# Will this change to a Trainium2 kernel pass its check?

The kernel runs 3 model parts in a row (wan, longf, mobilellm) on the 8 cores of one Trainium2 chip. It is written with Tile and Bass and kept as a source tree under src/, which a build step joins into one file. The check builds it, runs it in the instruction-level simulator with the race detector on, and compares the outputs with a reference. The source before the change passes.

## The change

~~~diff
--- a/src/common/exchange.py
+++ b/src/common/exchange.py
@@ -29,7 +29,7 @@
 class Net:
     def __init__(self, tc):
         self.tc, self.nc, self.open, self.shared = tc, tc.nc, {}, {}
-        self.lines, self.turn, self.pairs = 0, 0, [[], []]
+        self.lines, self.turn, self.pairs, self.owed = 0, 0, [[], []], []
     def _peer(self, arm, rank, to, n):
         p = get_cc_xor_peer_info(arm.logical, rank ^ to, node_id_4=arm.node_id_4)
         return dict(pid=p.peer_pid, routing_id=p.peer_routing_id, dma_engine_mask=_mask(p.peer_dma_mask, n))
@@ -70,7 +70,10 @@
             engine.clobber_nop([engine.lower_ap(d if _is_ap(d) else d[:]) for d in t.dsts])
             engine.nop().then_inc(here, 1)
         t.dsts = []
+    def owe(self, name):
+        self.owed.append(name)
     def retire(self, engine, *names):
+        names, self.owed = [*self.owed, *names], []
         ts = [self.open.pop(name) for name in names]
         srcs, gone = [s for t in ts for s in t.srcs], self.local(f"gone_{engine.engine.name}")
         with self.tc.tile_critical(done={(gone, 1): srcs}):
--- a/src/common/order.py
+++ b/src/common/order.py
@@ -12,9 +12,11 @@
         for _ in range(n or 0):
             next(stage, None)
 def pipeline(n, *steps):
-    for i in range(n + max(skew for skew, _ in steps)):
-        for skew, work in steps:
-            if 0 <= i - skew < n:
-                work(i - skew)
+    for i in range(n + max(step[0] for step in steps if step)):
+        for step in steps:
+            if step is None:
+                yield
+            elif 0 <= i - step[0] < n:
+                step[1](i - step[0])
         yield
 
--- a/src/common/residual.py
+++ b/src/common/residual.py
@@ -9,10 +9,9 @@
         net.land(t, ctx.nc.vector)
         add(c, part, recv)
     for c in range(chunks + 1 + lag):
-        ps = product(c) if c < chunks else None
         if late is not None:
             send(c - 1, late)
-        late = ps
+        late = product(c) if c < chunks else None
         if c > lag:
             join(c - lag - 1)
         if c == chunks + lag:
--- a/src/common/softmax.py
+++ b/src/common/softmax.py
@@ -15,12 +15,14 @@
     nc = ctx.nc
     nc.vector.reciprocal(st[:, 3:4], st[:, 2:3])
     nc.vector.tensor_scalar(p, p, st[:, 3:4], None, op0=ALU.mult)
-def flip(ctx, ring, p, blocks, out, copy):
+def transposes(ctx, ring, p, blocks):
     nc, m, n = ctx.nc, p.shape[0], blocks[0][1]
     ps = ctx.banks.take(ring, (128, len(blocks), m), BF16)
     for b, (a, _) in enumerate(blocks):
         nc.tensor.transpose(ps[:n, b, :], p[:, a:a + n], ctx.consts.ident[:m, :m])
-    copy(out, ps[:n, :, :])
+    return ps[:n, :, :]
+def flip(ctx, ring, p, blocks, out, copy):
+    copy(out, transposes(ctx, ring, p, blocks))
 def masked_scores(ctx, ps, q, keys, mask):
     nc, m = ctx.nc, ps.shape[0]
     for k, at, n in keys:
--- a/src/wan/attention.py
+++ b/src/wan/attention.py
@@ -1,13 +1,13 @@
 from src.common.matmul import accumulate
 from src.common.order import pipeline
-from src.common.softmax import divide, exponents, flip
+from src.common.softmax import divide, exponents, transposes
 from src.common.types import F32
 from src.common.vectors import wide
 from src.wan.config import HEADS, T
 S, TR, AV = (4, 6), (3,), (2,)
 def attend(ctx, keys, values, mix):
     nc, a, vec = ctx.nc, ctx.arena, ctx.vecs["wan"]
-    q, rq, ps, p, pT, st, out = a["qT"], a["rq"], {}, {}, {}, {}, {}
+    q, rq, ps, p, flipped, pT, st, out = a["qT"], a["rq"], {}, {}, {}, {}, {}, {}
     def scores(u):
         t, i = divmod(u, HEADS)
         ps[u] = ctx.banks.take(S, (128, 1024), F32)
@@ -19,8 +19,10 @@
         exponents(ctx, ps[u][:], p[u][:], st[u], rq[:, t:t + 1])
     def turn(u):
         divide(ctx, p[u][:], st[u])
+        flipped[u] = transposes(ctx, TR, p[u][:], [(128 * b, 128) for b in range(8)])
+    def copy(u):
         pT[u] = a.next("pT")
-        flip(ctx, TR, p[u][:], [(128 * b, 128) for b in range(8)], pT[u][:], nc.vector.tensor_copy if u % 3 == 2 else nc.scalar.copy)
+        (nc.vector.tensor_copy if u % 3 == 2 else nc.scalar.copy)(pT[u][:], flipped[u])
     def sums(u):
         t, i = divmod(u, HEADS)
         g, j = divmod(i, 4)
@@ -32,5 +34,5 @@
         if i in (3, 5):
             g, n = i // 4, i % 4 + 1
             nc.vector.tensor_add(mix[t][:, 4 * g:4 * g + n, :], out[g][:, 0:n, :], wide(vec.col("b_v", 4 * g, n), 128))
-    yield from pipeline(2 * HEADS, (0, scores), (1, weights), (2, turn), (4, keep), (3, sums))
+    yield from pipeline(2 * HEADS, (4, keep), (3, copy), (0, scores), (1, weights), (3, sums), None, (2, turn))
 
--- a/src/wan/layer.py
+++ b/src/wan/layer.py
@@ -26,8 +26,6 @@
     for t in range(2):
         ln1.residual(ctx, t, res[t])
         yield
-    start.source_products(ctx)
-    yield
 def keys(ctx, fetch_more):
     a, nc, vec = ctx.arena, ctx.nc, ctx.vecs["early"]
     sq, sums = a.next("sq"), []
@@ -40,10 +38,8 @@
     t = proj.post_key_sums(ctx, "kstat", sq, "kstat", "kstat_in")
     ctx.stream.hold(ctx.net, t)
     ctx.stream.ahead(2)
-    start.memory_rows(ctx)
+    start.more_vectors(ctx)
     start.source_vectors(ctx)
-    ctx.stream.ahead(3)
-    start.more_vectors(ctx)
     fetch_more()
     yield
     rk = a.next("rk")
@@ -71,14 +67,18 @@
     yield
 def source_positions(ctx):
     yield from start.memory(ctx)
+    start.source_products(ctx)
+    yield
     yield from source.project(ctx)
     ctx.source_sent = source.send(ctx)
+    yield
 def before_out(ctx):
     yield from mod.land(ctx, 24, ctx.nc.tensor)
     mod.biases(ctx)
     yield
+def source_norm(ctx):
     yield from source.finish(ctx, ctx.source_sent)
-    ctx.net.retire(ctx.nc.vector, "source")
+    ctx.net.owe("source")
     yield
 def run(ctx, clear_first, fetch_more, prepare, half_done):
     a, net, nc = ctx.arena, ctx.net, ctx.nc
@@ -88,27 +88,28 @@
     k, v, small = keys(ctx, fetch_more), values(ctx, clear_first), after_keys(ctx, res)
     play((k, 1), (small, 1), (k, HEADS + 1), (small, 1), (v, 2), (k, None), (v, None), (small, 1), (queries(ctx), None), (small, None))
     ctx.stream.hold(net, ctx.arrivals[-1])
-    drain(mod.own_part(ctx, ["w_mod_b.0", "w_mod_b.1"]), source_positions(ctx))
     ctx.vecs["wan"].turn(TURN)
     proj.query_scale(ctx, "q", ctx.q_sums, a["qstat"], a["qstat_in"], a["rq"])
-    pieces = before_out(ctx)
+    own, pieces, gate, keep = mod.own_part(ctx, ["w_mod_b.0", "w_mod_b.1"]), source_positions(ctx), before_out(ctx), source_norm(ctx)
     for t in ctx.arrivals[:3]:
         net.land(t, nc.tensor)
     k_tiles = [a["k_own"], *ctx.k_in]
     v_rows = [v[:, t, :] for v in (a["v_own"], *ctx.v_in) for t in range(2)]
     mix, xb, cq, stat, stat_in, rc = ([a.next(n) for _ in range(2)] for n in ("mixT", "x1", "cqT", "cstat", "cstat_in", "rc"))
     look = attention.attend(ctx, k_tiles, v_rows, mix)
-    out = [reduce.attention_out(ctx, t, "w_o", mix[t], xb[t], "in_o", half_res=res[t], scale=2, bias_row=0) for t in range(2)]
+    out = [reduce.attention_out(ctx, t, (0, 1), "w_o", mix[t], xb[t], "in_o", half_res=res[t], scale=2, bias_row=0) for t in range(2)]
     query = [cross.queries(ctx, t, xb[t], cq[t], stat[t], stat_in[t]) for t in range(2)]
-    play((look, 3))
+    play((look, 6))
     for t in ctx.arrivals[3:]:
         net.land(t, nc.tensor)
-    play((look, 1), (pieces, 1), (look, 1), (pieces, 1), (look, 1), (pieces, 1), (look, 3), (pieces, 1), (look, 1), (pieces, None), (out[0], 1), (look, 1), (out[0], 1), (look, 1), (out[0], 1), (look, 1), (out[0], 1), (look, 1),
-         (out[0], 1), (look, 1), (out[0], 1), (look, None), (out[0], 1), (query[0], 1))
+    for beside in ([], [(own, 2)], [(own, None), (pieces, 1)], [(pieces, 1)], [(pieces, 2)], [(pieces, 3)], [(pieces, 2)], [(gate, 1), (pieces, 1)],
+                   [(gate, None), (pieces, None)], [(out[0], 1)], [(out[0], 1), (keep, 1)], [(out[0], 1), (keep, 1)], [(out[0], 1), (keep, None)]):
+        play((look, 1), *beside, (look, 1))
+    play((out[0], None), (query[0], 1))
     net.retire(nc.tensor, "k_near", "k_far", "k_hop", "v_near", "v_far", "v_hop")
     mix2, xb2 = [a.next("mixT") for _ in range(2)], [a.next("x2") for _ in range(2)]
     seek = [cross.attend(ctx, t, cq[t], stat[t], stat_in[t], rc[t], mix2[t]) for t in range(2)]
-    out2 = [reduce.attention_out(ctx, t, "w_co", mix2[t], xb2[t], "in_co", res=xb[t], bias_row=2) for t in range(2)]
+    out2 = [reduce.attention_out(ctx, t, (0, 1), "w_co", mix2[t], xb2[t], "in_co", res=xb[t], bias_row=2) for t in range(2)]
     h2 = [a.next("h2T") for _ in range(2)]
     norm = [ffn.norm(ctx, xb2[t], h2[t]) for t in range(2)]
     play((query[0], 1), (out[1], 1), (query[0], 2), (out[1], 1), (query[0], 1), (out[1], 1), (seek[0], 1), (out[1], 1), (seek[0], 3),
--- a/src/wan/mod.py
+++ b/src/wan/mod.py
@@ -35,13 +35,13 @@
 def land(ctx, at, engine):
     nc, a, (n, rows, t) = ctx.nc, ctx.arena, ctx.mod_sent
     ctx.net.land(t, engine)
-    ps = ctx.banks.take((0,), (128, RANKS * n), F32)
+    ps = ctx.banks.take((0, 1), (128, RANKS * n), F32)
     nc.tensor.transpose(ps[:], rows[0:RANKS * n], ctx.consts.exact[:RANKS * n, :RANKS * n])
     yield
     nc.vector.tensor_add(a["mods"][:, at:at + RANKS * n], ps[:], ctx.vecs["b_mod"].col("b_mod", at, RANKS * n))
     i = 0 if at == 0 else 1
     nc.vector.tensor_scalar(a["mod_plus"][:, i, :], mod(ctx, 3 * i + 1, 0, KT), 1.0, None, op0=ALU.add)
-    ctx.net.retire(nc.vector, f"mod{n}")
+    ctx.net.owe(f"mod{n}")
     yield
 def biases(ctx):
     nc, a, vec = ctx.nc, ctx.arena, ctx.vecs["wan"]
--- a/src/wan/plan.py
+++ b/src/wan/plan.py
@@ -11,17 +11,17 @@
         Buf("b_vrows", (72, 128), BF16, s, s), Buf("b_vcols", (128, 72), F32, s, "w_att"),
         Buf("e_vrows", (24, 128), BF16, s, "w_mod"), Buf("e_vcols", (128, 24), F32, s, "w_q"),
         Buf("w_vrows", (96, 128), BF16, s, "w_mem"), Buf("w_vcols", (128, 96), F32, s, "w_down"),
-        Buf("s_vrows", (8, 128), BF16, s, "w_mem"), Buf("s_vcols", (128, 8), F32, s, "w_mem"),
-        Buf("bg", (128, 12), F32, s, "w_q"), Buf("gg", (128, 2), F32, s, "w_mem"), Buf("bg_source", (128, 2), F32, s, "w_mem"),
+        Buf("s_vrows", (8, 128), BF16, s, "w_att"), Buf("s_vcols", (128, 8), F32, s, "w_att"),
+        Buf("bg", (128, 12), F32, s, "w_q"), Buf("gg", (128, 2), F32, s, "w_att"), Buf("bg_source", (128, 2), F32, s, "w_att"),
         Buf("mod_own", (128, 6), F32, s, "w_att", copies=2), Buf("mod_rows", (6, 128), F32, s, "w_att", copies=2),
         Buf("mods_rows", (48, 128), F32, s, "w_att", copies=2), Buf("mods", (128, 72), F32, s, "w_down"),
         Buf("mod_plus", (128, 2, KT), F32, s, "w_up"), Buf("mod_bias", (128, 3, KT), F32, s, "w_down"),
         *(Buf(f"x_rows{t}", (128, 1536), BF16, s, "w_q") for t in range(2)), Buf("hello", (1, 8), F32, s, "m_out", copies=2), Buf("n_rows", (128, 2, 1536), BF16, s, "w_mod"),
         Buf("bn", (128, 2, 3, 6), F32, s, s), Buf("mv", (128, 2, 2), F32, s, s),
         Buf("nT", (128, 2, KT, 128), BF16, s, "w_mod"),
-        Buf("mem_rows", (128, 2, 1536), BF16, s, "w_mem"), Buf("memT", (128, KT, MEM), BF16, "w_q", "w_mem"),
+        Buf("memT", (128, KT, MEM), BF16, "w_att", "w_att"),
         Buf("ck_part", (128, 2, MEM), BF16, "w_mem", "w_att"), Buf("cv_part", (128, 2, 192), BF16, "w_mem", "w_att"),
-        Buf("ck_sq", (128, 2, MEM), BF16, "w_mem", "w_mem"), Buf("ck_sum", (1, MEM), F32, "w_mem", "w_att"), Buf("ck_sums", (8, MEM), F32, s, "w_att"),
+        Buf("ck_sq", (128, 2, MEM), BF16, "w_att", "w_att"), Buf("ck_sum", (1, MEM), F32, "w_mem", "w_att"), Buf("ck_sums", (8, MEM), F32, s, "w_att"),
         Buf("x0h", (128, KT, 128), BF16, s, "w_cross", copies=2), Buf("x2h", (128, 2, KT, 128), BF16, "w_up", "l_in"),
         Buf("hT", (128, 2, KT, 128), BF16, "w_mod", "w_q"),
         Buf("cs_rows", (128, 2, 2, 64), BF16, s, "w_kv"), Buf("cs_twice", (128, 2, 2, 128), BF16, s, "w_kv"),
@@ -44,7 +44,7 @@
         Buf("in_o", (128, 4, 128), BF16, "w_q", "w_cross", copies=6),
         Buf("in_co", (128, 4, 128), BF16, "w_att", "w_up", copies=6),
         Buf("in_down", (128, 4, 128), BF16, "w_ln2", "l_qkv", copies=6),
-        Buf("cqT", (128, 6, 128), BF16, "w_att", "w_ln2", copies=2), Buf("csq", (128, 6, 128), BF16, "w_att", "w_cross", copies=1),
+        Buf("cqT", (128, 6, 128), BF16, "w_cross", "w_ln2", copies=2), Buf("csq", (128, 6, 128), BF16, "w_cross", "w_cross", copies=1),
         Buf("cstat", (128, 1), F32, s, "w_down", copies=2), Buf("cstat_in", (128, 1), F32, s, "w_down", copies=2),
         Buf("rc", (128, 1), F32, s, "w_down", copies=2),
         Buf("mean", (128, 128), F32, "w_ln2", "w_up", copies=2), Buf("rstd", (128, 128), F32, "w_ln2", "w_up", copies=2),
@@ -64,6 +64,7 @@
     for c in range(2):
         at = bass.ds(rank * 768 + 3072 + 384 * c, 384)
         out.append(Load(f"w_mod_b.{c}", ((0, 128, (12, 384)), None, tall(ins["wan_w_mod"], at))))
+    out.append(Load("w_mem", ((0, 128, (2, 1536)), None, ins["wan_mem"].rearrange("(t p) d -> p t d", p=128))))
     out.append(Load("w_ckv", ((0, 128, (12, 192)), None, tall(ins["wan_w_ck"], slice(0, 192))),
                     ((12 * 192, 128, (12, 192)), None, tall(ins["wan_w_cv"], slice(0, 192)))))
     for w in ("w_o", "w_cq", "w_co"):
--- a/src/wan/proj.py
+++ b/src/wan/proj.py
@@ -41,7 +41,7 @@
     nc, a = ctx.nc, ctx.arena
     ctx.net.land(t, nc.vector)
     nc.vector.tensor_add(out[:], a[stat][:], a[stat_in][:])
-    ctx.net.retire(nc.vector, name)
+    ctx.net.owe(name)
     rsqrt(ctx, out[:], out[:], D, EPS)
 def row_sums(ctx, ring, name, sq, stat, stat_in, tokens):
     nc = ctx.nc
@@ -54,7 +54,7 @@
     nc = ctx.nc
     ctx.net.land(t, nc.vector)
     nc.vector.tensor_add(out[:], stat[:], stat_in[:])
-    ctx.net.retire(nc.vector, name)
+    ctx.net.owe(name)
     rsqrt(ctx, out[:], out[:], D, EPS, factor=SCALE)
 def values(ctx, weight, src, out):
     nc = ctx.nc
--- a/src/wan/reduce.py
+++ b/src/wan/reduce.py
@@ -2,11 +2,10 @@
 from src.common.residual import share_and_add
 from src.common.types import ACT, F32
 from src.wan.mod import mod
-ACC = (0, 1)
-def attention_out(ctx, t, weight, mix, xb, recv, half_res=None, res=None, scale=None, bias_row=0):
+def attention_out(ctx, t, ring, weight, mix, xb, recv, half_res=None, res=None, scale=None, bias_row=0):
     nc, bias = ctx.nc, ctx.arena["mod_bias"]
     def product(c):
-        ps = ctx.banks.take(ACC, (128, 4, 128), F32)
+        ps = ctx.banks.take(ring, (128, 4, 128), F32)
         for j in range(4):
             m = 4 * c + j
             w, at = ctx.stream.get(f"{weight}.{m // 6}", shape=(6, 768)), 128 * (m % 6)
--- a/src/wan/source.py
+++ b/src/wan/source.py
@@ -3,26 +3,40 @@
 from src.common.norms import rsqrt
 from src.common.types import ACT, F32
 from src.wan.config import D, EPS, KT, MEM
-ACC = (0, 1, 2, 3)
+ACC = (0, 1)
 COLS = 192
 def project(ctx):
     nc, a, vec = ctx.nc, ctx.arena, ctx.vecs["source"]
     mem, ck, cv, sq = a["memT"], a["ck_part"], a["cv_part"], a["ck_sq"]
     wk, wv = ctx.stream.get("w_ckv", shape=(12, COLS)), ctx.stream.get("w_ckv", 12 * COLS, shape=(12, COLS))
-    for j, n in enumerate((128, 64)):
+    sizes = (128, 64)
+    def key_product(j, n):
         ps = ctx.banks.take(ACC, (128, MEM), F32)
         accumulate(nc, ps[:n], [(wk[:, k, 128 * j:128 * j + n], mem[:, k, :]) for k in range(KT)])
+        return ps
+    def keep_keys(j, n, ps):
         nc.scalar.activation(ck[:n, j, :], ps[:n], ACT.Identity, bias=a["bg_source"][:n, j:j + 1], scale=a["gg"][:n, j:j + 1])
         nc.scalar.activation(sq[:n, j, :], ps[:n], ACT.Square, bias=vec.col("b_ck", j)[:n])
-        yield
-    ps = ctx.banks.take(ACC, (1, MEM), F32)
-    accumulate(nc, ps[:], [(ctx.consts.ones[:n, 0:1], sq[:n, j, :]) for j, n in enumerate((128, 64))])
-    nc.vector.tensor_copy(a["ck_sum"][:], ps[:])
-    for t in range(2):
+    def value_product(t):
         ps = ctx.banks.take(ACC, (128, COLS), F32)
         accumulate(nc, ps[:], [(mem[:, k, 128 * t:128 * t + 128], wv[:, k, :]) for k in range(KT)])
-        nc.scalar.copy(cv[:, t, :], ps[:])
-        yield
+        return ps
+    ps = key_product(0, 128)
+    yield
+    keep_keys(0, 128, ps)
+    ps = key_product(1, 64)
+    yield
+    keep_keys(1, 64, ps)
+    ps = value_product(0)
+    yield
+    nc.scalar.copy(cv[:, 0, :], ps[:])
+    ps = value_product(1)
+    yield
+    nc.scalar.copy(cv[:, 1, :], ps[:])
+    ps = ctx.banks.take(ACC, (1, MEM), F32)
+    accumulate(nc, ps[:], [(ctx.consts.ones[:n, 0:1], sq[:n, j, :]) for j, n in enumerate(sizes)])
+    yield
+    nc.vector.tensor_copy(a["ck_sum"][:], ps[:])
 def send(ctx):
     a = ctx.arena
     ck, cv, sums = a["ck"], a["cv"], a["ck_sums"]
--- a/src/wan/start.py
+++ b/src/wan/start.py
@@ -1,12 +1,13 @@
 from src.common.fetch import fetch
+from src.common.softmax import transposes
 from src.common.transpose import rows_to_cols
 from src.common.vectors import Vectors
 from src.wan.config import KT
-RING = (4, 5, 6, 7)
+RING, BESIDE = (4, 5, 6, 7), (0, 1)
 def tokens(ctx):
     for t in range(2):
         x = ctx.arena[f"x_rows{t}"]
-        fetch(ctx, ctx.nc.sync, f"x{t}", [(x[:], ctx.ins["wan_x"][128 * t:128 * t + 128, :])], [x])
+        fetch(ctx, ctx.nc.scalar, f"x{t}", [(x[:], ctx.ins["wan_x"][128 * t:128 * t + 128, :])], [x])
 def inputs(ctx):
     nc, a, ins = ctx.nc, ctx.arena, ctx.ins
     fetch(ctx, nc.scalar, "cond", [(a["cond_rows"][:], ins["wan_cond"].rearrange("o (t p) -> (o t) p", p=128))], [a["cond_rows"]])
@@ -26,7 +27,7 @@
     ctx.nc.vector.tensor_mul(ctx.arena["bg"][:, 0:12], v.col("b_q", 0, 12), v.col("g_qn", 0, 12))
 def source_products(ctx):
     nc, a, v = ctx.nc, ctx.arena, ctx.vecs["source"]
-    v.turn(RING)
+    v.turn(BESIDE)
     nc.vector.tensor_mul(a["gg"][:], v.col("g_ckn", 0, 2), v.col("g_cqn", 0, 2))
     nc.vector.tensor_mul(a["bg_source"][:], v.col("b_ck", 0, 2), a["gg"][:])
 def rotary(ctx):
@@ -39,13 +40,14 @@
         out = a[("cosT", "sinT")[i]]
         for t in range(2):
             rows_to_cols(ctx, RING, twice[:, i, t, :], 1, lambda k0, n, ps: nc.vector.tensor_copy(out[:, 128 * t:128 * t + 128], ps[:, 0, :]))
-def memory_rows(ctx):
-    rows = ctx.arena["mem_rows"]
-    fetch(ctx, ctx.nc.sync, "mem", [(rows[:], ctx.ins["wan_mem"].rearrange("(t p) d -> p t d", p=128))], [rows])
 def memory(ctx):
-    nc, a = ctx.nc, ctx.arena
-    for t in range(2):
-        cols = a["memT"][:, :, 128 * t:128 * t + 128]
-        rows_to_cols(ctx, RING, a["mem_rows"][:, t], KT, lambda k0, n, ps: nc.scalar.copy(cols[:, k0:k0 + n, :], ps[:, :, :]), 6)
+    nc, rows, late = ctx.nc, ctx.stream.get("w_mem", shape=(2, 1536)), None
+    for u in range(5):
+        if late:
+            nc.scalar.copy(*late)
+        if u < 4:
+            t, part = divmod(u, 2)
+            cols = ctx.arena["memT"][:, 6 * part:6 * part + 6, 128 * t:128 * t + 128]
+            late = cols, transposes(ctx, BESIDE, rows[:, t, 768 * part:768 * part + 768], [(128 * k, 128) for k in range(6)])
         yield
 
~~~

## Review

The change moves retire calls into an owed list, reorders the attention pipeline and moves memory rows into a streamed load. Which files does src/ hold, so that the exchange and the arena can be located?

~~~text
$ wc -l src/*
     1 src/NAME
   206 src/build.py
    69 src/common/arena.py
    41 src/common/consts.py
    15 src/common/context.py
   109 src/common/exchange.py
     5 src/common/fetch.py
     6 src/common/matmul.py
    36 src/common/norms.py
    19 src/common/order.py
    11 src/common/pipeline.py
     7 src/common/rank0.py
    20 src/common/residual.py
    28 src/common/softmax.py
    52 src/common/stream.py
     9 src/common/tables.py
     9 src/common/transpose.py
     6 src/common/types.py
    28 src/common/vectors.py
    39 src/longf/attention.py
    17 src/longf/config.py
    21 src/longf/handover.py
    38 src/longf/layer.py
    17 src/longf/output.py
    36 src/longf/plan.py
    42 src/longf/qkv.py
    24 src/longf/start.py
    57 src/longf/sublayer.py
    11 src/main.py
    38 src/mobilellm/attention.py
    16 src/mobilellm/config.py
    44 src/mobilellm/handover.py
    53 src/mobilellm/layer.py
    45 src/mobilellm/plan.py
    60 src/mobilellm/qkv.py
    24 src/mobilellm/start.py
    97 src/mobilellm/sublayer.py
    52 src/schedule.py
    35 src/wan/attention.py
    22 src/wan/config.py
    74 src/wan/cross.py
    78 src/wan/ffn.py
   126 src/wan/layer.py
    26 src/wan/ln1.py
    53 src/wan/mod.py
    19 src/wan/output.py
    82 src/wan/plan.py
    67 src/wan/proj.py
    25 src/wan/reduce.py
    52 src/wan/source.py
    50 src/wan/start.py
  2117 total
~~~

The listing shows src/common/exchange.py with 109 lines and arena.py with 69. The change defers Net.retire through a new owed list. What do open, land and retire do with names and semaphores in exchange.py?

~~~text
$ cat -n src/common/exchange.py | sed -n '1,80p'
1	from dataclasses import dataclass
2	from concourse.replica_groups import get_cc_xor_peer_info
3	N_ARMS = 128
4	RANKS = 8
5	@dataclass
6	class Send:
7	    to: int
8	    out: object
9	    src: object
10	    engines: int = 16
11	    def count(self, rank):
12	        return min(self.engines, 16 if (self.to ^ rank) < 4 else 8)
13	@dataclass
14	class Line:
15	    recv: object
16	    sent: object
17	    arrived: int = 0
18	    left: int = 0
19	@dataclass
20	class Transfer:
21	    line: Line
22	    arrive: int
23	    leave: int
24	    dsts: list
25	    srcs: list
26	def _mask(full, n):
27	    bits = [b for b in range(16) if full >> b & 1][:n]
28	    return sum(1 << b for b in bits)
29	class Net:
30	    def __init__(self, tc):
31	        self.tc, self.nc, self.open, self.shared = tc, tc.nc, {}, {}
32	        self.lines, self.turn, self.pairs = 0, 0, [[], []]
33	    def _peer(self, arm, rank, to, n):
34	        p = get_cc_xor_peer_info(arm.logical, rank ^ to, node_id_4=arm.node_id_4)
35	        return dict(pid=p.peer_pid, routing_id=p.peer_routing_id, dma_engine_mask=_mask(p.peer_dma_mask, n))
36	    def local(self, name):
37	        if name not in self.shared:
38	            self.shared[name] = self.tc.alloc_semaphore("net_" + name)
39	        return self.shared[name]
40	    def line(self, name):
41	        self.lines += 1
42	        return Line(*(self.tc.alloc_semaphore(f"{name}{self.lines}_{end}", fresh=True) for end in ("recv", "sent")))
43	    def post(self, name, table, dsts, srcs, after=None, line=None):
44	        nc = self.nc
45	        sends = {r: table(r) for r in range(RANKS)}
46	        arrive = {r: sum(s.count(q) for q in sends for s in sends[q] if s.to == r) for r in range(RANKS)}
47	        leave = {r: sum(s.count(r) for s in sends[r]) for r in range(RANKS)}
48	        line = line or self.line(name)
49	        all_in, all_out = max(arrive.values()), max(leave.values())
50	        line.arrived, line.left = line.arrived + all_in, line.left + all_out
51	        t = Transfer(line, line.arrived, line.left, dsts, srcs)
52	        posted = self.local("posted")
53	        with self.tc.tile_critical(done={(posted, 1): srcs + dsts}):
54	            if after is not None:
55	                nc.gpsimd.wait_ge(after.line.recv, after.arrive)
56	            for arm in nc.gpsimd.switch_core_id(n=N_ARMS):
57	                r = arm.logical % RANKS
58	                for s in sends[r]:
59	                    nc.gpsimd.remote_dma(s.out, s.src, remote_sem=line.recv, local_sem=line.sent, **self._peer(arm, r, s.to, s.count(r)))
60	                for sem, short in ((line.recv, all_in - arrive[r]), (line.sent, all_out - leave[r])):
61	                    if short:
62	                        nc.gpsimd.sem_inc(sem, short)
63	            nc.gpsimd.nop().then_inc(posted, 1)
64	        self.open[name] = t
65	        return t
66	    def land(self, t, engine):
67	        here = self.local(f"here_{engine.engine.name}")
68	        with self.tc.tile_critical(done={(here, 1): t.dsts}):
69	            engine.wait_ge(t.line.recv, t.arrive)
70	            engine.clobber_nop([engine.lower_ap(d if _is_ap(d) else d[:]) for d in t.dsts])
71	            engine.nop().then_inc(here, 1)
72	        t.dsts = []
73	    def retire(self, engine, *names):
74	        ts = [self.open.pop(name) for name in names]
75	        srcs, gone = [s for t in ts for s in t.srcs], self.local(f"gone_{engine.engine.name}")
76	        with self.tc.tile_critical(done={(gone, 1): srcs}):
77	            for t in ts:
78	                engine.wait_ge(t.line.sent, t.leave)
79	            engine.clobber_nop([engine.lower_ap(s if _is_ap(s) else s[:]) for s in srcs])
80	            engine.nop().then_inc(gone, 1)
~~~

Net.open holds a transfer until retire at lines 73 to 80 waits on line.sent and clobbers the sources on the given engine; the plan change moves several buffers to other lifetimes. How does src/common/arena.py place a buffer?

~~~text
$ cat -n src/common/arena.py | sed -n '1,69p'
1	from dataclasses import dataclass
2	from concourse import mybir
3	BANK = 2048
4	LIMIT = 212_800
5	@dataclass(frozen=True)
6	class Buf:
7	    name: str
8	    shape: tuple
9	    dtype: object
10	    first: str
11	    last: str
12	    copies: int = 1
13	    @property
14	    def slot_bytes(self):
15	        n = 1
16	        for d in self.shape[1:]:
17	            n *= d
18	        return -(-n * mybir.dt.size(self.dtype) // 32) * 32
19	    @property
20	    def bytes(self):
21	        return self.slot_bytes * self.copies
22	def place(bufs, stages):
23	    at = {s: i for i, s in enumerate(stages)}
24	    span = {b.name: (at[b.first], at[b.last]) for b in bufs}
25	    long = lambda b: 1 + span[b.name][1] - span[b.name][0]
26	    for key in (lambda b: -b.bytes * long(b), lambda b: -b.bytes * long(b) ** 2, lambda b: -b.bytes * long(b) ** 0.5,
27	                lambda b: (-long(b), -b.bytes), lambda b: -b.bytes, lambda b: (span[b.name][0], -b.bytes)):
28	        placed, lost = _lowest(sorted(bufs, key=key), span)
29	        if not lost:
30	            return placed
31	    raise AssertionError(f"SBUF plan: no room for {lost}")
32	def _lowest(bufs, span):
33	    placed = {}
34	    for b in bufs:
35	        lo, hi = span[b.name]
36	        assert lo <= hi, b.name
37	        taken = sorted((placed[o.name], placed[o.name] + o.bytes) for o in bufs
38	                       if o.name in placed and span[o.name][0] <= hi and lo <= span[o.name][1])
39	        off = 0
40	        for a, z in taken:
41	            if off + b.bytes <= a:
42	                break
43	            off = max(off, z)
44	        if off + b.bytes > LIMIT:
45	            return placed, b.name
46	        placed[b.name] = off
47	    return placed, None
48	class Arena:
49	    def __init__(self, pool, bufs, stages):
50	        self.pool, self.bufs = pool, {b.name: b for b in bufs}
51	        assert len(self.bufs) == len(bufs), "two buffers of one name"
52	        self.offsets, self.made, self.turn = place(bufs, stages), {}, {}
53	    def __getitem__(self, name):
54	        if name not in self.made:
55	            self.made[name] = self.next(name)
56	        return self.made[name]
57	    def next(self, name):
58	        b = self.bufs[name]
59	        turn = self.turn[name] = self.turn.get(name, -1) + 1
60	        off = self.offsets[name] + b.slot_bytes * (turn % b.copies)
61	        return self.pool.tile(list(b.shape), b.dtype, name=f"{name}_{turn}", offset=off)
62	class Banks:
63	    def __init__(self, pool):
64	        self.pool, self.turn, self.count = pool, {}, 0
65	    def take(self, ring, shape, dtype):
66	        turn = self.turn[ring] = self.turn.get(ring, -1) + 1
67	        self.count += 1
68	        bank = ring[turn % len(ring)]
69	        return self.pool.tile(list(shape), dtype, name=f"ps{self.count}", offset=bank * BANK)
~~~

The plan change renames lifetimes from w_mem to w_att and moves memory rows into a load. What lifetimes does src/wan/plan.py give before the change?

~~~text
$ cat -n src/wan/plan.py | sed -n '1,80p'
1	from concourse import bass
2	from src.common.arena import Buf
3	from src.common.stream import Load, tall
4	from src.common.types import BF16, F32
5	from src.wan.config import FF_OWN, KT, MEM, T, UP_TILES
6	STAGES = ["w_start", "w_mod", "w_kv", "w_q", "w_mem", "w_att", "w_cross", "w_ln2", "w_up", "w_down", "w_out"]
7	def bufs():
8	    s = "w_start"
9	    return [
10	        Buf("cond_rows", (12, 128), BF16, s, s), Buf("condT", (128, 12), BF16, s, "w_att"),
11	        Buf("b_vrows", (72, 128), BF16, s, s), Buf("b_vcols", (128, 72), F32, s, "w_att"),
12	        Buf("e_vrows", (24, 128), BF16, s, "w_mod"), Buf("e_vcols", (128, 24), F32, s, "w_q"),
13	        Buf("w_vrows", (96, 128), BF16, s, "w_mem"), Buf("w_vcols", (128, 96), F32, s, "w_down"),
14	        Buf("s_vrows", (8, 128), BF16, s, "w_mem"), Buf("s_vcols", (128, 8), F32, s, "w_mem"),
15	        Buf("bg", (128, 12), F32, s, "w_q"), Buf("gg", (128, 2), F32, s, "w_mem"), Buf("bg_source", (128, 2), F32, s, "w_mem"),
16	        Buf("mod_own", (128, 6), F32, s, "w_att", copies=2), Buf("mod_rows", (6, 128), F32, s, "w_att", copies=2),
17	        Buf("mods_rows", (48, 128), F32, s, "w_att", copies=2), Buf("mods", (128, 72), F32, s, "w_down"),
18	        Buf("mod_plus", (128, 2, KT), F32, s, "w_up"), Buf("mod_bias", (128, 3, KT), F32, s, "w_down"),
19	        *(Buf(f"x_rows{t}", (128, 1536), BF16, s, "w_q") for t in range(2)), Buf("hello", (1, 8), F32, s, "m_out", copies=2), Buf("n_rows", (128, 2, 1536), BF16, s, "w_mod"),
20	        Buf("bn", (128, 2, 3, 6), F32, s, s), Buf("mv", (128, 2, 2), F32, s, s),
21	        Buf("nT", (128, 2, KT, 128), BF16, s, "w_mod"),
22	        Buf("mem_rows", (128, 2, 1536), BF16, s, "w_mem"), Buf("memT", (128, KT, MEM), BF16, "w_q", "w_mem"),
23	        Buf("ck_part", (128, 2, MEM), BF16, "w_mem", "w_att"), Buf("cv_part", (128, 2, 192), BF16, "w_mem", "w_att"),
24	        Buf("ck_sq", (128, 2, MEM), BF16, "w_mem", "w_mem"), Buf("ck_sum", (1, MEM), F32, "w_mem", "w_att"), Buf("ck_sums", (8, MEM), F32, s, "w_att"),
25	        Buf("x0h", (128, KT, 128), BF16, s, "w_cross", copies=2), Buf("x2h", (128, 2, KT, 128), BF16, "w_up", "l_in"),
26	        Buf("hT", (128, 2, KT, 128), BF16, "w_mod", "w_q"),
27	        Buf("cs_rows", (128, 2, 2, 64), BF16, s, "w_kv"), Buf("cs_twice", (128, 2, 2, 128), BF16, s, "w_kv"),
28	        Buf("cosT", (128, T), F32, s, "w_q"), Buf("sinT", (128, T), F32, s, "w_q"),
29	        Buf("xg", (128, 2, T), BF16, "w_kv", "w_q", copies=3), Buf("sq", (128, 6, T), BF16, "w_kv", "w_q"),
30	        Buf("t1", (128, 2, T), F32, "w_kv", "w_q", copies=2), Buf("t3", (128, 2, T), F32, "w_kv", "w_kv", copies=3),
31	        Buf("kstat", (128, T), F32, "w_kv", "w_q"), Buf("kstat_in", (128, T), F32, s, "w_kv"),
32	        Buf("rk", (128, T), F32, "w_kv", "w_att", copies=2),
33	        Buf("qstat", (128, 2), F32, s, "w_down"), Buf("qstat_in", (128, 2), F32, s, "w_down"), Buf("rq", (128, 2), F32, s, "w_down"),
34	        Buf("ck", (128, 6, MEM), BF16, s, "w_ln2"), Buf("cv", (128, 2, 768), BF16, s, "w_ln2"),
35	        Buf("k_own", (128, 6, T), BF16, "w_kv", "w_att"), Buf("k_in", (128, 6, T), BF16, s, "w_att", copies=3),
36	        Buf("v_own", (128, 2, 768), BF16, "w_kv", "w_att"), Buf("v_in", (128, 2, 768), BF16, s, "w_att", copies=3),
37	        Buf("qT", (128, 6, T), BF16, "w_q", "w_att"),
38	        Buf("p", (128, 1024), BF16, "w_att", "w_ln2", copies=3),
39	        Buf("pT", (128, 8, 128), BF16, "w_att", "w_ln2", copies=2),
40	        Buf("st", (128, 8), F32, s, "w_down", copies=6),
41	        Buf("mixT", (128, 6, 128), BF16, "w_att", "w_up", copies=2),
42	        Buf("x1", (128, KT, 128), BF16, "w_att", "w_ln2", copies=2), Buf("x2", (128, KT, 128), BF16, "w_cross", "w_up", copies=2),
43	        Buf("part", (128, 4, 128), BF16, "w_att", "l_qkv", copies=6),
44	        Buf("in_o", (128, 4, 128), BF16, "w_q", "w_cross", copies=6),
45	        Buf("in_co", (128, 4, 128), BF16, "w_att", "w_up", copies=6),
46	        Buf("in_down", (128, 4, 128), BF16, "w_ln2", "l_qkv", copies=6),
47	        Buf("cqT", (128, 6, 128), BF16, "w_att", "w_ln2", copies=2), Buf("csq", (128, 6, 128), BF16, "w_att", "w_cross", copies=1),
48	        Buf("cstat", (128, 1), F32, s, "w_down", copies=2), Buf("cstat_in", (128, 1), F32, s, "w_down", copies=2),
49	        Buf("rc", (128, 1), F32, s, "w_down", copies=2),
50	        Buf("mean", (128, 128), F32, "w_ln2", "w_up", copies=2), Buf("rstd", (128, 128), F32, "w_ln2", "w_up", copies=2),
51	        Buf("sq2", (128, KT, 128), BF16, "w_ln2", "w_up"),
52	        Buf("h2T", (128, KT, 128), BF16, "w_ln2", "w_up", copies=2),
53	        Buf("hid", (128, UP_TILES, T), BF16, "w_up", "w_down"),
54	        Buf("x3T", (128, KT, T), BF16, "w_down", "l_qkv"), Buf("x3b", (128, 8, 6, 32), BF16, "w_down", "l_att"),
55	        Buf("y_rows", (128, 2, 1536), BF16, "w_out", "m_out"),
56	    ]
57	def loads(ins, rank):
58	    out = [Load("w_mod_a", ((0, 128, (12, 384)), None, tall(ins["wan_w_mod"], bass.ds(rank * 384, 384))))]
59	    def tall12(w, c, n=384):
60	        out.append(Load(f"{w}.{c}", ((0, 128, (12, n)), None, tall(ins["wan_" + w], slice(384 * c, 384 * c + n)))))
61	    for w in ("w_k", "w_v", "w_q"):
62	        for c in range(2):
63	            tall12(w, c)
64	    for c in range(2):
65	        at = bass.ds(rank * 768 + 3072 + 384 * c, 384)
66	        out.append(Load(f"w_mod_b.{c}", ((0, 128, (12, 384)), None, tall(ins["wan_w_mod"], at))))
67	    out.append(Load("w_ckv", ((0, 128, (12, 192)), None, tall(ins["wan_w_ck"], slice(0, 192))),
68	                    ((12 * 192, 128, (12, 192)), None, tall(ins["wan_w_cv"], slice(0, 192)))))
69	    for w in ("w_o", "w_cq", "w_co"):
70	        for c in range(2):
71	            if w == "w_cq":
72	                tall12(w, c)
73	            else:
74	                out.append(Load(f"{w}.{c}", ((0, 128, (6, 768)), None, tall(ins["wan_" + w], slice(768 * c, 768 * c + 768)))))
75	    for c in range(6):
76	        tall12("w_up", c, min(384, FF_OWN - 384 * c))
77	    down = ins["wan_w_down"]
78	    for c in range(6):
79	        cols = slice(256 * c, 256 * c + 256)
80	        out.append(Load(f"w_down.{c}", ((0, 128, (17, 256)), None, tall(down[0:17 * 128, :], cols)),
~~~

Open hazard: kstat ends at w_q in plan.py line 31, yet its retire is now owed until a later retire. When does share_and_add in src/common/residual.py retire?

~~~text
$ cat -n src/common/residual.py | sed -n '1,20p'
1	def share_and_add(ctx, name, part_buf, recv_buf, chunks, product, finish, add, lag=3):
2	    net, lines, sent, late = ctx.net, ctx.net.pair_lines(chunks), [], None
3	    def send(c, ps):
4	        part, recv = ctx.arena.next(part_buf), ctx.arena.next(recv_buf)
5	        finish(c, part, ps)
6	        sent.append((part, recv, net.swap(f"{name}.{c}", recv, part, lines[c])))
7	    def join(c):
8	        part, recv, t = sent[c]
9	        net.land(t, ctx.nc.vector)
10	        add(c, part, recv)
11	    for c in range(chunks + 1 + lag):
12	        ps = product(c) if c < chunks else None
13	        if late is not None:
14	            send(c - 1, late)
15	        late = ps
16	        if c > lag:
17	            join(c - lag - 1)
18	        if c == chunks + lag:
19	            net.retire(ctx.nc.vector, *(f"{name}.{i}" for i in range(chunks)))
20	        yield
~~~

share_and_add line 19 retires on nc.vector in the last of chunks + 1 + lag steps, so under the change the owed names join there or at another retire. A late kstat retire could block a w_mem or w_att tile lying on kstat. Which plans, stages and fixed buffers does src/schedule.py combine into one arena?

~~~text
$ cat -n src/schedule.py | sed -n '1,52p'
1	from src.common import consts
2	from src.common.arena import Arena, Banks
3	from src.common.context import Ctx
4	from src.common.exchange import Net
5	from src.common.order import chain
6	from src.common.rank0 import store
7	from src.common.stream import Stream, ring_bufs
8	from src.common.tables import Tables
9	from src.common.types import BF16
10	from src.longf import handover as longf_handover
11	from src.longf import layer as longf
12	from src.longf import output as longf_output
13	from src.longf import plan as longf_plan
14	from src.longf import qkv as longf_qkv
15	from src.longf import start as longf_start
16	from src.mobilellm import handover as mobilellm_handover
17	from src.mobilellm import layer as mobilellm
18	from src.mobilellm import plan as mobilellm_plan
19	from src.mobilellm import start as mobilellm_start
20	from src.wan import layer as wan
21	from src.wan import output as wan_output
22	from src.wan import plan as wan_plan
23	from src.wan import start as wan_start
24	def run(tc, ins, outs, sbuf, psum):
25	    nc = tc.nc
26	    stages = wan_plan.STAGES + longf_plan.STAGES + mobilellm_plan.STAGES
27	    arena = Arena(sbuf, [*ring_bufs(stages, "w_cross"), *consts.bufs(stages), *wan_plan.bufs(), *longf_plan.bufs(stages[0]), *mobilellm_plan.bufs(stages[0])], stages)
28	    ctx = Ctx(nc, tc, ins, outs, arena, Banks(psum))
29	    ctx.net, ctx.tables = Net(tc), Tables(nc)
30	    holds = [nc.dram_tensor(f"y{i}_hold", shape, BF16) for i, shape in enumerate(([1024, 1536], [640, 768]))]
31	    with tc.manual_schedule():
32	        wan_start.tokens(ctx)
33	        ctx.rank = nc.partition_id()
34	        ctx.stream = Stream(tc, arena, wan_plan.loads(ins, ctx.rank) + longf_plan.loads(ins) + mobilellm_plan.loads(ins), "w_up.4")
35	        ctx.consts = consts.Consts(ctx)
36	        handed = []
37	        rest = wan.run(ctx, lambda c: (longf_qkv.halo_buffers(c), mobilellm.clear_first(c)), lambda: (longf_start.fetches(ctx), mobilellm_start.fetches(ctx)),
38	                chain(longf.prepare(ctx), mobilellm.prepare(ctx)), lambda: handed.append(longf_handover.send(ctx)))
39	        mobilellm.clear_shares(ctx)
40	        longf.run(ctx, handed[0], chain(rest, wan_output.rows(ctx)), lambda: handed.append(mobilellm_handover.send_columns(ctx)))
41	        longf_output.rows(ctx)
42	        rows = mobilellm_handover.send_rows(ctx)
43	        h = mobilellm_handover.columns(ctx, handed[1])
44	        held = wan_output.send(ctx, holds[0]), longf_output.send(ctx, holds[1])
45	        def stores():
46	            ctx.stream.ahead(99)
47	            for i, t in enumerate(held):
48	                ctx.net.land(t, nc.sync)
49	                store(ctx, outs[i][:, :], holds[i][:, :])
50	        mobilellm.run(ctx, h, rows, stores)
51	        mobilellm.store_rows(ctx)
52	    ctx.net.retire(nc.sync, *list(ctx.net.open))
~~~

schedule.py line 31 uses manual_schedule, and line 27 places ring, consts and three plans in one arena, so kstat's offset follows from all of them. Which buffers, with which sizes and lifetimes, does src/mobilellm/plan.py add?

~~~text
$ cat -n src/mobilellm/plan.py | sed -n '1,45p'
1	from src.common.arena import Buf
2	from src.common.stream import Load, tall
3	from src.common.types import BF16, F32
4	from src.mobilellm.config import D, FF_TILES, HEADS, KEYS, KT, KV_WIDTH, SEEN, T
5	STAGES = ["m_in", "m_qkv", "m_att", "m_o", "m_norm", "m_ff", "m_down", "m_out"]
6	def bufs(start):
7	    return [
8	        Buf("m_vrows", (18, 128), BF16, start, "w_up"), Buf("m_vcols", (128, 18), F32, "w_up", "m_norm"),
9	        Buf("m_edge", (128, 3), F32, start, "w_up"), Buf("m_mask", (128, KEYS), BF16, "w_up", "m_att"),
10	        Buf("m_cs", (128, 2, 32), BF16, start, "m_qkv"),
11	        Buf("l_yb", (128, 5, 6, 32), BF16, "l_down", "m_att"),
12	        Buf("m_in", (128, 4, 6, 32), BF16, "w_kv", "m_in"), Buf("m_rows", (128, SEEN), BF16, "w_kv", "m_o"),
13	        Buf("m_sq", (128, 4, 6, 32), BF16, "m_in", "m_in"), Buf("m_rstd", (128, T), F32, "m_in", "m_in"),
14	        Buf("m_u", (128, 6, T), BF16, "m_in", "m_in"), Buf("m_hT", (128, KT, T), BF16, "m_in", "m_ff"),
15	        Buf("m_t1", (128, 12, 64), F32, "m_qkv", "m_qkv"), Buf("m_t2", (128, 12, 64), F32, "m_qkv", "m_qkv"),
16	        Buf("m_qk", (128, 12, 64), BF16, "m_qkv", "m_qkv"),
17	        Buf("m_q", (128, HEADS, T), BF16, "w_up", "m_att"),
18	        Buf("m_kv", (128, KV_WIDTH), BF16, "w_up", "m_att"), Buf("m_kv_in", (128, KV_WIDTH), BF16, start, "m_att", copies=3),
19	        Buf("m_p", (128, KEYS), BF16, "m_att", "m_att", copies=3), Buf("m_pT", (128, 4, 3, T), BF16, "m_att", "m_att", copies=2),
20	        Buf("m_st", (128, 4), F32, start, "m_out", copies=6),
21	        Buf("m_mix", (128, 5, T), BF16, "m_att", "m_o"),
22	        Buf("m_part", (128, 1, 384), BF16, "m_o", "m_down", copies=3),
23	        Buf("m_in_o", (128, 1, 384), BF16, "l_down", "m_o", copies=3), Buf("m_in_d", (128, 1, 384), BF16, "m_o", "m_down", copies=3),
24	        Buf("m_x1", (128, D), F32, "m_o", "m_out"), Buf("m_n", (128, D), BF16, "m_o", "m_norm"),
25	        Buf("m_ss", (128, 5), F32, start, "m_out"),
26	        Buf("m_gate", (128, 4, T), BF16, "m_ff", "m_ff", copies=2), Buf("m_hid", (128, FF_TILES, T), BF16, "m_ff", "m_down"),
27	        Buf("m_y", (128, D), BF16, "m_down", "m_out"), Buf("m_hold", (128, 4, 384), BF16, "m_qkv", "m_out", copies=2), Buf("m_both", (128, 2, 4, 384), BF16, "w_out", "m_out"),
28	        Buf("m_share", (128, 384), BF16, "m_down", "m_out"),
29	    ]
30	def loads(ins):
31	    w = {n: ins["mobilellm_w_" + n] for n in ("q", "k", "v", "o", "gate", "up", "down")}
32	    b = (0, 128, (9, 448))
33	    out = [
34	        Load("m_q", ((0, 128, (9, 512)), None, tall(w["q"], slice(0, 512)))),
35	        Load("m_qkv", (b, slice(0, 64), tall(w["q"], slice(512, 576))), (b, slice(64, 256), tall(w["k"], slice(0, 192))),
36	             (b, slice(256, 448), tall(w["v"], slice(0, 192)))),
37	        Load("m_o", ((0, 128, (4, D)), None, tall(w["o"][0:512, :], slice(0, D)))),
38	        Load("m_o_last", ((0, 64, (D,)), None, w["o"][512:576, :])),
39	    ]
40	    for c in range(3):
41	        for n in ("gate", "up"):
42	            out.append(Load(f"m_{n}.{c}", ((0, 128, (9, 512)), None, tall(w[n], slice(512 * c, 512 * c + 512)))))
43	    for c in range(3):
44	        out.append(Load(f"m_down.{c}", ((0, 128, (12, 384)), None, tall(w["down"], slice(384 * c, 384 * c + 384)))))
45	    return out
~~~

mobilellm's plan lines are now to be joined with the wan plan for kstat's placement. Which buffers, with which sizes and lifetimes, does src/longf/plan.py add?

~~~text
$ cat -n src/longf/plan.py | sed -n '1,36p'
1	from src.common.arena import Buf
2	from src.common.stream import Load, tall
3	from src.common.types import BF16, F32
4	from src.longf.config import FF_TILES, HEADS, KT, T, TILE, WINDOW
5	STAGES = ["l_in", "l_qkv", "l_att", "l_o", "l_up", "l_down", "l_out"]
6	def bufs(start):
7	    return [
8	        Buf("l_vrows", (64, 128), BF16, start, "w_up"), Buf("l_vcols", (128, 64), F32, "w_up", "l_out"),
9	        Buf("l_edge", (128, 2), F32, start, "w_up"), Buf("l_mask", (TILE, 2, WINDOW), BF16, "w_up", "l_att"),
10	        Buf("l_in", (128, 5, KT, 32), BF16, "w_kv", "l_in"), Buf("l_x", (128, KT, T), BF16, "l_in", "l_o"),
11	        Buf("l_q", (128, HEADS, T), BF16, "w_up", "l_att"),
12	        Buf("l_k", (128, 3, T), BF16, "l_qkv", "l_att"), Buf("l_v", (TILE, 2, 384), BF16, "l_qkv", "l_att"),
13	        Buf("l_k_in", (128, 3, T), BF16, start, "l_att", copies=2), Buf("l_v_in", (TILE, 2, 384), BF16, start, "l_att", copies=2),
14	        Buf("l_p", (TILE, WINDOW), BF16, "l_att", "l_att", copies=3), Buf("l_pT", (TILE, 5, TILE), BF16, "l_att", "l_att", copies=3),
15	        Buf("l_st", (TILE, 4), F32, start, "l_out", copies=6),
16	        Buf("l_mix", (128, 3, TILE), BF16, "l_att", "l_o", copies=2),
17	        Buf("l_part", (128, KT, TILE), BF16, "l_att", "l_down", copies=2),
18	        Buf("l_in_o", (128, KT, TILE), BF16, "w_down", "l_o", copies=2), Buf("l_in_d", (128, KT, TILE), BF16, "l_att", "l_down", copies=2),
19	        Buf("l_z", (128, KT, TILE), F32, "l_in", "l_out", copies=4), Buf("l_zb", (128, KT, TILE), BF16, "l_att", "l_out", copies=2),
20	        Buf("l_mean", (128, TILE), F32, "l_att", "l_out", copies=2), Buf("l_rstd", (128, TILE), F32, "l_att", "l_out", copies=2),
21	        Buf("l_x1", (128, KT, TILE), BF16, "l_att", "l_down", copies=2),
22	        Buf("l_pre", (128, KT, TILE), F32, "l_att", "l_down", copies=2), Buf("l_hid", (128, FF_TILES, TILE), BF16, "l_att", "l_down", copies=2),
23	        Buf("l_y", (128, KT, T), BF16, "l_down", "l_out"), Buf("l_rows", (TILE, 2, 768), BF16, "l_out", "m_out"),
24	    ]
25	def loads(ins):
26	    w = {n: ins["longf_w_" + n] for n in ("q", "k", "v", "o", "up", "down")}
27	    full = slice(0, 384)
28	    out = [
29	        Load("l_qk", ((0, 128, (6, 384)), None, tall(w["q"], full)), ((2304, 128, (6, 384)), None, tall(w["k"], full))),
30	        Load("l_vo", ((0, 128, (6, 384)), None, tall(w["v"], full)), ((2304, 128, (3, 768)), None, tall(w["o"], slice(0, 768)))),
31	    ]
32	    for c in range(2):
33	        out.append(Load(f"l_up.{c}", ((0, 128, (6, 768)), None, tall(w["up"], slice(768 * c, 768 * c + 768)))))
34	    for c in range(2):
35	        out.append(Load(f"l_down.{c}", ((0, 128, (12, 384)), None, tall(w["down"], slice(384 * c, 384 * c + 384)))))
36	    return out
~~~

The longf and mobilellm plans depend on config constants, and the consts buffers are placed in the same arena. Which values do the configs give for T, KT, MEM, HEADS and UP_TILES?

~~~text
$ grep -rnE '^[A-Z_, ]+ = |Buf\(.*(stages|s, s|first|last)' src
src/wan/proj.py:5:ACC, TURN = (0, 1, 2, 3), (4, 5, 6, 7)
src/wan/reduce.py:5:ACC = (0, 1)
src/wan/cross.py:9:S, TR, AV, ACC = (4, 5, 6, 7), (3,), (2,), (0, 1)
src/wan/config.py:1:NAME = "wan"
src/wan/config.py:2:D, T, MEM = 1536, 256, 256
src/wan/config.py:3:KT = D // 128
src/wan/config.py:4:HEADS, HD = 6, 128
src/wan/config.py:5:OWN = HEADS * HD
src/wan/config.py:6:FF, FF_OWN = 4480, 2240
src/wan/config.py:7:UP_TILES = 18
src/wan/config.py:8:EPS = 1e-6
src/wan/config.py:9:SCALE = 0.088388348
src/wan/config.py:10:KEYS = 1024
src/wan/config.py:11:CHUNK = 3
src/wan/config.py:12:SIDE, GROUP, ALL = "hbm", ("core_a", "core_b"), ("core_a", "core_b", "hbm")
src/wan/start.py:5:RING = (4, 5, 6, 7)
src/wan/source.py:6:ACC = (0, 1, 2, 3)
src/wan/source.py:7:COLS = 192
src/wan/plan.py:6:STAGES = ["w_start", "w_mod", "w_kv", "w_q", "w_mem", "w_att", "w_cross", "w_ln2", "w_up", "w_down", "w_out"]
src/wan/plan.py:10:        Buf("cond_rows", (12, 128), BF16, s, s), Buf("condT", (128, 12), BF16, s, "w_att"),
src/wan/plan.py:11:        Buf("b_vrows", (72, 128), BF16, s, s), Buf("b_vcols", (128, 72), F32, s, "w_att"),
src/wan/plan.py:20:        Buf("bn", (128, 2, 3, 6), F32, s, s), Buf("mv", (128, 2, 2), F32, s, s),
src/wan/mod.py:6:RING = (4, 5, 6, 7)
src/wan/attention.py:7:S, TR, AV = (4, 6), (3,), (2,)
src/wan/ffn.py:9:ACC, UP = (0, 1, 2, 3, 4, 5, 6, 7), (4, 5, 6, 7, 0, 1, 2)
src/wan/ln1.py:6:RING = (4, 5, 6, 7)
src/mobilellm/handover.py:7:FROM, TILE, FIRST = 160, 80, 128
src/mobilellm/config.py:1:D, T = 1152, 128
src/mobilellm/config.py:2:KT = D // 128
src/mobilellm/config.py:3:SEEN = 768
src/mobilellm/config.py:4:HEADS, KV, HD, RATIO = 9, 3, 64, 3
src/mobilellm/config.py:5:FF_TILES = 12
src/mobilellm/config.py:6:EPS = 1e-6
src/mobilellm/config.py:7:SCALE = 0.125
src/mobilellm/config.py:8:KEYS = 512
src/mobilellm/config.py:9:FAR = -(2.0 ** 100)
src/mobilellm/config.py:10:KV_WIDTH = 2 * T + KV * HD
src/mobilellm/config.py:11:SIDE, GROUP = "hbm", ("core_a", "core_b")
src/mobilellm/plan.py:5:STAGES = ["m_in", "m_qkv", "m_att", "m_o", "m_norm", "m_ff", "m_down", "m_out"]
src/mobilellm/sublayer.py:8:ACC = (0, 1, 2)
(85 lines in all)
~~~

The lines gave T 256, MEM 256, HEADS 6, KT 12 for wan and the mobilellm values, but not longf's config and consts.py. Which values do T, TILE, WINDOW, KT, HEADS and FF_TILES have in src/longf/config.py?

~~~text
$ grep -rnE = src/longf/config.py
1:D, T, TILE = 768, 160, 80
2:KT = D // 128
3:HEADS, HD = 6, 64
4:OWN = HEADS * HD
5:FF_TILES = 12
6:EPS = 1e-5
7:SCALE = 0.125
8:REACH = 128
9:WINDOW = 5 * TILE
10:FAR = -(2.0 ** 100)
11:SIDE = "hbm"
13:    out = {}
15:        out[f"longf_w_{n}"], out[f"longf_b_{n}"] = (None, SIDE), (SIDE,)
16:    out["longf_w_o"] = out["longf_w_down"] = (SIDE, None)
~~~

longf's constants are the last values of its plan. Which Buf entries and lifetimes does src/common/consts.py add to the arena?

~~~text
$ cat -n src/common/consts.py | sed -n '1,41p'
1	import numpy as np
2	from src.common.arena import Buf
3	from src.common.fetch import fetch
4	from src.common.types import ALU, BF16, F32
5	def bufs(stages):
6	    last = stages[-1]
7	    return [
8	        Buf("tables", (128, 2, 128), F32, stages[0], "w_att"),
9	        Buf("ident", (128, 128), BF16, stages[0], last),
10	        Buf("turn", (128, 128), BF16, stages[0], last),
11	        Buf("half", (128, 128), BF16, stages[0], last),
12	        Buf("ones", (128, 128), BF16, stages[0], last),
13	        Buf("exact_ones", (8, 128), F32, stages[0], last),
14	        Buf("values", (128, 16), F32, stages[0], last),
15	    ]
16	class Consts:
17	    def __init__(self, ctx):
18	        nc, arena = ctx.nc, ctx.arena
19	        table = np.zeros((128, 2, 128), np.float32)
20	        table[np.arange(128), 0, np.arange(128)] = 1.0
21	        even = np.arange(0, 128, 2)
22	        table[even + 1, 1, even] = -1.0
23	        table[even, 1, even + 1] = 1.0
24	        self.stage = arena["tables"]
25	        fetch(ctx, nc.scalar, "tables", [(self.stage[:], nc.inline_tensor(table, name="pair_tables")[:, :, :])], [self.stage])
26	        self.ident, self.turn, self.ones, self.half = (arena[n] for n in ("ident", "turn", "ones", "half"))
27	        self.exact_ones = arena["exact_ones"]
28	        nc.gpsimd.memset(self.ones[:], 1.0)
29	        nc.gpsimd.memset(self.exact_ones[:], 1.0)
30	        self.nc, self.values, self.known = nc, arena["values"], {}
31	        self.exact = self.stage[:, 0, :]
32	    def cast(self):
33	        self.nc.vector.tensor_copy(self.ident[:], self.stage[:, 0, :])
34	        self.nc.vector.tensor_copy(self.turn[:], self.stage[:, 1, :])
35	        self.nc.vector.tensor_scalar(self.half[:], self.stage[:, 0, :], 0.5, None, op0=ALU.mult)
36	    def value(self, x):
37	        if x not in self.known:
38	            at = self.known[x] = len(self.known)
39	            self.nc.gpsimd.memset(self.values[:, at:at + 1], x)
40	        at = self.known[x]
41	        return self.values[:, at:at + 1]
~~~

Worked by hand with the change's plan lines, the first key's order puts kstat at 175360 to 176384, inside copy 4 of in_co (171264 + 4 x 1024). When does src/wan/source.py last use ck_sums, and with which bank?

~~~text
$ cat -n src/wan/source.py | sed -n '1,52p'
1	from src.common.exchange import RANKS, Send
2	from src.common.matmul import accumulate
3	from src.common.norms import rsqrt
4	from src.common.types import ACT, F32
5	from src.wan.config import D, EPS, KT, MEM
6	ACC = (0, 1, 2, 3)
7	COLS = 192
8	def project(ctx):
9	    nc, a, vec = ctx.nc, ctx.arena, ctx.vecs["source"]
10	    mem, ck, cv, sq = a["memT"], a["ck_part"], a["cv_part"], a["ck_sq"]
11	    wk, wv = ctx.stream.get("w_ckv", shape=(12, COLS)), ctx.stream.get("w_ckv", 12 * COLS, shape=(12, COLS))
12	    for j, n in enumerate((128, 64)):
13	        ps = ctx.banks.take(ACC, (128, MEM), F32)
14	        accumulate(nc, ps[:n], [(wk[:, k, 128 * j:128 * j + n], mem[:, k, :]) for k in range(KT)])
15	        nc.scalar.activation(ck[:n, j, :], ps[:n], ACT.Identity, bias=a["bg_source"][:n, j:j + 1], scale=a["gg"][:n, j:j + 1])
16	        nc.scalar.activation(sq[:n, j, :], ps[:n], ACT.Square, bias=vec.col("b_ck", j)[:n])
17	        yield
18	    ps = ctx.banks.take(ACC, (1, MEM), F32)
19	    accumulate(nc, ps[:], [(ctx.consts.ones[:n, 0:1], sq[:n, j, :]) for j, n in enumerate((128, 64))])
20	    nc.vector.tensor_copy(a["ck_sum"][:], ps[:])
21	    for t in range(2):
22	        ps = ctx.banks.take(ACC, (128, COLS), F32)
23	        accumulate(nc, ps[:], [(mem[:, k, 128 * t:128 * t + 128], wv[:, k, :]) for k in range(KT)])
24	        nc.scalar.copy(cv[:, t, :], ps[:])
25	        yield
26	def send(ctx):
27	    a = ctx.arena
28	    ck, cv, sums = a["ck"], a["cv"], a["ck_sums"]
29	    def table(r):
30	        side, block = divmod(r, 4)
31	        out = [Send(q, sums[r:r + 1, :], a["ck_sum"][:], 1) for q in range(RANKS)]
32	        for g in range(4):
33	            to = 2 * g + side
34	            for j in range(3):
35	                head, half = divmod(3 * block + j, 2)
36	                rows = slice(64 * (j % 2), 64 * (j % 2) + 64)
37	                out.append(Send(to, ck[64 * half:64 * half + 64, head, :], a["ck_part"][rows, j // 2, :], 4))
38	            out += [Send(to, cv[:, t, COLS * block:COLS * block + COLS], a["cv_part"][:, t, :], 8) for t in range(2)]
39	        return out
40	    return ctx.net.post("source", table, [ck, cv, sums], [a["ck_part"], a["cv_part"], a["ck_sum"]])
41	def finish(ctx, sent):
42	    nc, a = ctx.nc, ctx.arena
43	    ctx.net.land(sent, nc.vector)
44	    ps = ctx.banks.take((3,), (128, MEM), F32)
45	    nc.tensor.matmul(ps[:], ctx.consts.exact_ones[:RANKS, :], a["ck_sums"][:], start=True, stop=True)
46	    rk = a.next("rk")
47	    rsqrt(ctx, rk[:], ps[:], D, EPS)
48	    yield
49	    for j in range(3):
50	        rows = a["ck"][:, 2 * j:2 * j + 2, :]
51	        nc.vector.tensor_mul(rows, rows, rk[:].unsqueeze(1).broadcast_to([128, 2, MEM]))
52	        yield
~~~

source.py line 45 is the last printed ck_sums use, and line 44 takes bank 3, which attention's flipped tile now holds only from turn to copy. Left open: the arena layout was worked by hand, and some short-lived late buffers were not placed. Does the changed kernel pass?

## Verdict

1. The change defers source retires, splits attention's turn and copy, interleaves source and modulation work on banks 0 and 1, streams memory rows and shifts lifetimes.
2. Retire risk, which weighs most: kstat ends at w_q (plan.py 31), and proj.py 44 retired it at once. Now residual.py 19 does, at out[0]'s end. By arena.py 26 to 47, kstat lies at 175360 to 176384, copy 4 of in_co (171264 + 4 x 1024). in_co is first used by out2 (layer.py 111), after that retire, so no wait cycle appears. This layout is hand-worked; late short-lived buffers were not placed, so it stays slightly open.
3. schedule.py 52 would pop an owed name twice, but later share_and_add retires empty the list first.
4. Banks 0 and 1: own_part ends before memory starts. Afterwards at most two tiles are pending: gate takes the other bank, and each source tile is copied before its bank is retaken.
5. Bank 3: source.py 44 runs between copy and turn, when flipped is consumed. Bank 2: keep precedes sums.
6. Six attention steps are three iterations; v lands before sums(0).

Forecast: passes.

## The check

~~~text
tile_stack_wan_longf_mobilellm.py: 49 modules, 1986 lines
Relative error of output 0 in the simulator: 4.532e-03
Relative error of output 1 in the simulator: 6.809e-03
Relative error of output 2 in the simulator: 7.194e-03
1 passed
~~~

## What the pass rests on

The check passed with all three outputs within error, which agrees with the owed retires joining the first later retire before their bytes are needed, though a pass alone does not show that reason. If owed names stay open until schedule.py line 52, does the build refuse the kernel, and in whose messages?

The join of owed names in Net.retire gives the sources owed by then, kstat and mod_rows among them, their last use at out[0]'s end, before x2 and in_co are written. By the hand-worked layout, x2 covers mod_rows at 189568 and in_co copy 4 covers kstat at 175360. Without the join, the last use of kstat and mod_rows is the final retire in schedule.py line 52, which comes after all of that work, while the writes of x2 and in_co on those bytes wait for it.

~~~diff
--- a/src/common/exchange.py
+++ b/src/common/exchange.py
@@ -73,7 +73,7 @@
     def owe(self, name):
         self.owed.append(name)
     def retire(self, engine, *names):
-        names, self.owed = [*self.owed, *names], []
+        names = list(names)
         ts = [self.open.pop(name) for name in names]
         srcs, gone = [s for t in ts for s in t.srcs], self.local(f"gone_{engine.engine.name}")
         with self.tc.tile_critical(done={(gone, 1): srcs}):
~~~

Tile's scheduler likely reports a deadlock at the build, with in_co, x2 or another later tile waiting for the slot of kstat or mod_rows, before any simulated core runs.

~~~text
tile_stack_wan_longf_mobilellm.py: 49 modules, 1986 lines
E   concourse.bass_interp.DeadlockException: Deadlock detected!
E   Tile in_co_4_13930 (needed by I-26992, InstRemoteWaitInc from src/common/exchange.py:53) is waiting for a slot of tag 'offset=175360 bytes=1024 bufs=1 align_bytes=32' of pool 'arena' (bufs=1); all of that tag's slots are held by kstat_0_1906.
E   If the tiles on a line above must be live at the same time, raise bufs= for their tag or give some of them another tag.
E   If tiles on the same bytes must be live at the same time, give one of them other bytes, for example with offset= or a larger ring window.
Core 0 deadlocked waiting for tile slot in_co_4_13930 (space=SB, bytes=131072, tag=Some("offset=175360 bytes=1024 bufs=1 align_bytes=32_arena_95")) in I-26992
(cores stuck: [0]; every core's waits and its program are in check.log)
1 failed
~~~

## Why

In the changed kernel, Net.owe in src/common/exchange.py puts off the retire of kstat, and the next Net.retire takes the owed names with it. For kstat that is the call on nc.vector in share_and_add at the end of out[0], emitted before out2 uses in_co. The try that dropped this join left kstat to the final retire in src/schedule.py, and Tile's scheduler stopped the build: in_co_4 waited for the slot at offset 175360, held by kstat_0. That try dropped the join for every owed name, so it does not isolate kstat, and it says nothing of the bank order or the attention steps. In these runs, the kernel passed where kstat's retire was emitted before the first in_co tile, and the build deadlocked where it was left to the final retire.

Read before the verdict: src/common/exchange.py:1-80, src/common/arena.py:1-69, src/wan/plan.py:1-80, src/common/residual.py:1-20, src/schedule.py:1-52, src/mobilellm/plan.py:1-45, src/longf/plan.py:1-36, src/common/consts.py:1-41, src/wan/source.py:1-52.
